# Will this change to a Trainium2 kernel pass its check?

The kernel runs 3 model parts in a row (bertb, ebf, cerebras) on the 8 cores of one Trainium2 chip. It is written with Tile and Bass and kept as a source tree under src/, which a build step joins into one file. The check builds it, runs it in the instruction-level simulator with the race detector on, and compares the outputs with a reference. The source before the change passes.

## The change

~~~diff
--- a/src/common/stream.py
+++ b/src/common/stream.py
@@ -8,7 +8,6 @@
     halves: list
     done: int
     third: tuple = ()
-    offset: int = 0
 def by_chunks(source, k):
     rows = slice(None)
     return [((rows, slice(0, k)), source[:, 0:k]), ((rows, slice(k, None)), source[:, k:])]
@@ -20,15 +19,11 @@
     after: int
     third: tuple
 def place(arena, units):
-    out, ring = {}, []
+    out = {}
     for u, unit in enumerate(units):
         assert len(unit.halves) == 2, unit.name
-        after = 0
-        if not unit.offset:
-            after = ring[-N_SLOT].done if len(ring) >= N_SLOT else 0
-            ring.append(unit)
-        offset = unit.offset or BASE + (len(ring) - 1) % N_SLOT * SLOT
-        out[unit.name] = Placed(unit.name, arena.place(unit.name, unit.shape, BF16, offset), u, unit.halves, after, unit.third)
+        t = arena.place(unit.name, unit.shape, BF16, BASE + u % N_SLOT * SLOT)
+        out[unit.name] = Placed(unit.name, t, u, unit.halves, units[u - N_SLOT].done if u >= N_SLOT else 0, unit.third)
     return out
 def load(nc, s, units):
     for p in units:
--- a/src/ebf/attend.py
+++ b/src/ebf/attend.py
@@ -68,7 +68,7 @@
     tables.load(k, tables.LOG_EXP)
     k.nc.scalar.wait_ge(k.s.pool, n.pool)
     exponential(k, n, 0)
-def emit(k, n, diagonals):
+def emit(k, n):
     nc, s, att, t = k.nc, k.s, k.s.att, k.t
     for h in range(HEADS):
         if h + 1 < HEADS:
@@ -78,11 +78,11 @@
         if h == 0:
             nc.tensor.wait_ge(s.dve, n.dve - 9)
         elif h == 1:
-            conv.taps(k, n.pe, n.dve, diagonals[0], 0, 7)
+            conv.taps(k, n.pe, n.dve, 0, 7)
         elif h == 3:
-            conv.taps(k, n.pe + 2, n.dve + 1, diagonals[1], 1, 7)
+            conv.taps(k, n.pe + 2, n.dve + 1, 1, 7)
         elif h == 5:
-            conv.taps(k, n.pe + 3, n.dve + 2, diagonals[2], 2, 7)
+            conv.taps(k, n.pe + 3, n.dve + 2, 2, 7)
         elif h == 7:
             conv.project(k, n.pe + 4, n.dve + 3, 0, 7)
         turn(k, n, h)
--- a/src/ebf/conv.py
+++ b/src/ebf/conv.py
@@ -3,10 +3,9 @@
 from src.common.types import ALU
 from src.common.vec import column
 from src.ebf.config import MID, NEAR, TAPS
-def taps(k, pe, dve, pool, g, bank):
+def taps(k, pe, dve, g, bank):
     nc, s, t = k.nc, k.s, k.t
     nc.tensor.wait_ge(s.dve, dve)
-    nc.tensor.wait_ge(s.pool, pool)
     for c in range(4 * g, 4 * g + 4):
         u = t["uT"][:, c, :].rearrange("p (g q) -> p g q", g=3)
         op = accumulate(nc, k.arena.bank(bank, 128, MID, MID * (c % 4)), [(t["dg7"][:, c, j, :], u[:, :, j : j + NEAR]) for j in range(TAPS)])
--- a/src/ebf/merge.py
+++ b/src/ebf/merge.py
@@ -44,7 +44,6 @@
     nc, s, t = k.nc, k.s, k.t
     nc.tensor.wait_ge(s.dve, n.dve)
     nc.tensor.wait_ge(s.act, n.act)
-    nc.tensor.wait_ge(s.pool, n.pool)
     for b in range(2):
         ps = pair(k.arena, 4, 128)[:, b]
         part = slice(384 * b, 384 * b + 384)
@@ -62,6 +61,7 @@
         else:
             nc.vector.wait_ge(s.pe, n.pe + g + 1)
             nc.vector.tensor_copy(out, k.arena.bank(g, 128, 4 * OWN).rearrange("p (c q) -> p c q", c=4)).then_inc(s.dve, 1)
+    nc.tensor.wait_ge(s.pool, n.pool)
     tables.load(k, tables.SILU)
     for i in range(2):
         stream.arrived(nc.tensor, s, k.u[f"ebf_merge{i}"])
--- a/src/ebf/plan.py
+++ b/src/ebf/plan.py
@@ -68,11 +68,11 @@
         window = lambda q: bass.AP(pbpad, pid * -32 + (736 - 256 * (2 - q) + 6 * b * PB), [[1, 40], [PB, 6], [1, D]])
         parts = [(slice(40 * q, 40 * q + 40), window(q)) for q in range(3)]
         return Unit(f"ebf_bias{b}", [LOC, 6, D], parts[0:2], PE_ATTEND + 2 + 4 * b, parts[2])
-    part = lambda b, done, offset=0: Unit(f"ebf_in{b}", [128, 6, D], by_chunks(w("in", D * b, D * b + D), 3), PE_GATE + done, (), offset)
+    part = lambda b, done: Unit(f"ebf_in{b}", [128, 6, D], by_chunks(w("in", D * b, D * b + D), 3), PE_GATE + done)
     out = [
-        Unit("ebf_k", [128, 6, D], by_chunks(w("k", 0, D), 3), PE_KEYS + 7, (), A.DIAG),
-        Unit("ebf_v", [128, 6, D], by_chunks(w("v", 0, D), 3), PE_GATE, (), A.DIAG + A.SLOT),
-        part(2, 6, A.DIAG + 2 * A.SLOT), part(3, 12), bias(0), part(0, 19), part(1, 26),
+        Unit("ebf_k", [128, 6, D], by_chunks(w("k", 0, D), 3), PE_KEYS + 7),
+        Unit("ebf_v", [128, 6, D], by_chunks(w("v", 0, D), 3), PE_GATE),
+        part(2, 6), part(3, 12), bias(0), part(0, 19), part(1, 26),
         Unit("ebf_q", [128, 6, D], by_chunks(w("q", 0, D), 3), PE_SCALE),
         bias(1),
     ]
--- a/src/ebf/taps.py
+++ b/src/ebf/taps.py
@@ -1,22 +1,17 @@
 from src.common.types import ALU
 from src.common.vec import column
 from src.ebf.config import LOC, OWN, own
-from src.ebf.plan import PE_GATE
-def gate(k, n, lo, hi):
-    k.nc.gpsimd.wait_ge(k.s.pe, PE_GATE + 6)
-    k.nc.gpsimd.wait_ge(k.s.pool, n.pool)
-    diagonals(k, "dg7", column("ebf_taps"), 7, lo, hi)
-    return n._replace(pool=n.pool + hi - lo)
+def gate(k, n):
+    b_q = k.t["vec"][:, column("ebf_b_q") : column("ebf_b_q") + 6]
+    k.nc.vector.tensor_scalar(b_q, b_q, 0.125, None, ALU.mult).then_inc(k.s.dve, 1)
+    diagonals(k, "dg7", column("ebf_taps"), 7)
+    return n._replace(dve=n.dve + 13)
 def merge(k, n):
     mid = k.t["vec"][:, column("ebf_merge_taps") + 12 : column("ebf_merge_taps") + 24]
-    k.nc.gpsimd.tensor_scalar(mid, mid, 1.0, None, ALU.add).then_inc(k.s.pool, 1)
-    k.nc.gpsimd.wait_ge(k.s.pool, n.pool + 1)
-    diagonals(k, "dg3", column("ebf_merge_taps"), 3, 0, 12)
-    return n._replace(pool=n.pool + 13)
-def query_bias(k, n):
-    b_q = k.t["vec"][:, column("ebf_b_q") : column("ebf_b_q") + 6]
-    k.nc.vector.tensor_scalar(b_q, b_q, 0.125, None, ALU.mult).then_inc(k.s.dve, 1)
-    return n._replace(dve=n.dve + 1)
+    k.nc.vector.tensor_scalar(mid, mid, 1.0, None, ALU.add).then_inc(k.s.dve, 1)
+    k.nc.vector.wait_ge(k.s.dve, n.dve + 1)
+    diagonals(k, "dg3", column("ebf_merge_taps"), 3)
+    return n._replace(dve=n.dve + 13)
 def select(k, n):
     k.nc.gpsimd.memset(k.t["ones_f"][:], 1.0).then_inc(k.s.pool, 1)
     for name, first in (("sel", OWN), ("ha_own", OWN), ("qT", LOC)):
@@ -34,10 +29,10 @@
     for name in ("mT", "hid1T"):
         k.nc.gpsimd.memset(k.t[name][:, :, OWN:], 0.0).then_inc(k.s.pool, 1)
     return n._replace(pool=n.pool + 2)
-def diagonals(k, out, first, taps, lo, hi):
+def diagonals(k, out, first, taps):
     t, shape = k.t, [128, taps, 128]
-    for c in range(lo, hi):
+    for c in range(12):
         tap = t["vec"][:, first + c : first + c + 12 * (taps - 1) + 1 : 12]
         eye = t["ident"][:].unsqueeze(1).broadcast_to(shape)
-        k.nc.gpsimd.tensor_tensor(t[out][:, c], eye, tap.unsqueeze(2).broadcast_to(shape), ALU.mult).then_inc(k.s.pool, 1)
+        k.nc.vector.tensor_tensor(t[out][:, c], eye, tap.unsqueeze(2).broadcast_to(shape), ALU.mult).then_inc(k.s.dve, 1)
 
--- a/src/schedule.py
+++ b/src/schedule.py
@@ -55,11 +55,10 @@
     stream.load(nc, s, early[:6])
     load.rows_sync(k)
     load.own_sync(k, pid)
-    stream.load(nc, s, early[6:10])
+    stream.load(nc, s, early[6:])
     vec.load(nc, s, k.ins, t["vec_rows"])
     cer_load.columns(k, pid)
     ebf_load.position_bias(k)
-    stream.load(nc, s, early[10:])
     n = project.frames(k, n)
     n = project.emit(k, n)
     n = project.half_of_b(k, n)
@@ -79,7 +78,8 @@
     n = norms.norm_a(k, n)
     exchange.grant(k, "kv_free", pe=projected)
     normed = n.dve
-    n = taps.query_bias(k, n)
+    n = taps.gate(k, n)
+    n = taps.merge(k, n)
     before_up = n
     ffn.up(k, n, normed)
     n = ffn.down(k, before_up)
@@ -92,8 +92,6 @@
     n = taps.prob_rows(k, n)
     n = norms.norm_m0(k, n, bertb_plan.PE_END)
     exchange.grant(k, "hand_free", dve=n.dve)
-    n = taps.gate(k, n, 0, 4)
-    first = n.pool
     n = gate.up(k, n)
     n = ebf_project.queries(k, n)
     queries = n
@@ -101,10 +99,7 @@
     ebf_attend.begin(k, queries._replace(pe=n.pe))
     n = gate.gains(k, n)
     n = taps.late_pads(k, n)
-    rest = n.pool
-    n = taps.gate(k, n, 4, 12)
-    n = taps.merge(k, n)
-    n = ebf_attend.emit(k, n, (first, rest + 4, rest + 8))
+    n = ebf_attend.emit(k, n)
     output.send(k, n)
     n = cer_load.zero(k, n)
     cer_load.rows(k, n, pid)
~~~

## Review

The diff drops Unit.offset, so ebf_k, ebf_v and ebf_in2 leave A.DIAG and join the common slot ring, and it moves the dg7 and dg3 builds from gpsimd to the vector engine. This look at src/common/stream.py, the first file of the diff, asks how units get their slots, what each load waits for, and on which queues it goes.

~~~text
$ cat -n src/common/stream.py | sed -n '1,65p'
1	from typing import NamedTuple
2	from src.common.arena import BASE, N_SLOT, SLOT
3	from src.common.sems import N_LOAD
4	from src.common.types import BF16
5	class Unit(NamedTuple):
6	    name: str
7	    shape: list
8	    halves: list
9	    done: int
10	    third: tuple = ()
11	    offset: int = 0
12	def by_chunks(source, k):
13	    rows = slice(None)
14	    return [((rows, slice(0, k)), source[:, 0:k]), ((rows, slice(k, None)), source[:, k:])]
15	class Placed(NamedTuple):
16	    name: str
17	    tensor: object
18	    number: int
19	    halves: list
20	    after: int
21	    third: tuple
22	def place(arena, units):
23	    out, ring = {}, []
24	    for u, unit in enumerate(units):
25	        assert len(unit.halves) == 2, unit.name
26	        after = 0
27	        if not unit.offset:
28	            after = ring[-N_SLOT].done if len(ring) >= N_SLOT else 0
29	            ring.append(unit)
30	        offset = unit.offset or BASE + (len(ring) - 1) % N_SLOT * SLOT
31	        out[unit.name] = Placed(unit.name, arena.place(unit.name, unit.shape, BF16, offset), u, unit.halves, after, unit.third)
32	    return out
33	def load(nc, s, units):
34	    for p in units:
35	        if p.after:
36	            nc.sync.wait_ge(s.pe, p.after)
37	        if p.number >= N_LOAD:
38	            nc.sync.wait_ge(s.load[p.number % N_LOAD], 32 * (p.number // N_LOAD))
39	        for index, source in p.halves:
40	            nc.sync.dma_start(out=p.tensor[index], in_=source).then_inc(s.load[p.number % N_LOAD], 16)
41	        if p.third:
42	            nc.sync.dma_start(out=p.tensor[p.third[0]], in_=p.third[1]).then_inc(s.first[p.name], 16)
43	def arrived(engine, s, p):
44	    engine.wait_ge(s.load[p.number % N_LOAD], 32 * (p.number // N_LOAD + 1))
45	    if p.third:
46	        engine.wait_ge(s.first[p.name], 16)
~~~

stream.py showed it: lines 28-37 give a ring unit the slot of the unit N_SLOT earlier, and nc.sync waits in program order on s.pe for that unit's done (line 36) before the load. The diff merges early[6:10] and early[10:] ahead of vec.load in src/schedule.py. Which loads now stand ahead of vec.load, and where do the moved taps calls fall?

~~~text
$ cat -n src/schedule.py | sed -n '28,107p'
28	        t = early | late
29	        shapes = {"y0": [1280, 768], "y1": [768, 768], "y1_all": [256, 768], "xpad": [264, 768], "pbpad": [12, ebf_plan.PB]}
30	        dram = {name: nc.dram_tensor(f"{name}_rows", shape, BF16) for name, shape in shapes.items()}
31	        k = Kernel(nc, sems.alloc(tc), t, {}, arena, ins, dram)
32	        d0, d1 = k.s.done
33	        first = [x[:] for x in early.values()] + [arena.psum[:]] + [dram[x][:] for x in ("y1", "y1_all", "xpad", "pbpad")]
34	        with tc.tile_critical(name="bertb_ebf", done={(d0, 1): [dram["y0"][:]], (d0, 2): first}):
35	            first_loads(k)
36	            pid = nc.sync.partition_id()
37	            k.u.update(stream.place(arena, bertb_plan.units(ins) + ebf_plan.units(ins, dram["pbpad"], pid) + cer_plan.units(ins, pid)))
38	            first += [u.tensor[:] for u in k.u.values()]
39	            n = bertb(k, pid)
40	            n = ebf(k, n, pid)
41	        store(nc, tc, pid, [(outs[0][:, :], dram["y0"][:, :])])
42	        last = [x[:] for name, x in late.items() if name != "y2_all0"] + [t[name][:] for name in cer_plan.FROM_BEFORE]
43	        last += [u.tensor[:] for u in k.u.values() if u.name.startswith("cerebras")] + [arena.psum[:], dram["y1_all"][:]]
44	        with tc.tile_critical(name="cerebras", done={(d1, 1): [dram["y1"][:]], (d1, 2): [t["y2_all0"][:]], (d1, 3): last}):
45	            cerebras(k, n, pid)
46	        pairs = [(outs[2][128 * i : 128 * i + 128, :], t[f"y2_all{i}"][:]) for i in range(2)]
47	        store(nc, tc, pid, [(outs[1][:, :], dram["y1"][:, :])] + pairs)
48	def first_loads(k):
49	    consts.load_id(k.nc, k.s, k.t)
50	    load.first(k)
51	def bertb(k, pid):
52	    nc, s, t = k.nc, k.s, k.t
53	    n = consts.emit(nc, s, Counts(), k.arena, t)
54	    early = [u for u in k.u.values() if not u.after]
55	    stream.load(nc, s, early[:6])
56	    load.rows_sync(k)
57	    load.own_sync(k, pid)
58	    stream.load(nc, s, early[6:10])
59	    vec.load(nc, s, k.ins, t["vec_rows"])
60	    cer_load.columns(k, pid)
61	    ebf_load.position_bias(k)
62	    stream.load(nc, s, early[10:])
63	    n = project.frames(k, n)
64	    n = project.emit(k, n)
65	    n = project.half_of_b(k, n)
66	    n = attend_order.emit(k, n)
67	    n = ffn.pads(k, n)
68	    n = mix.send_segs(k, n)
69	    n = mix.send_rest(k, n)
70	    padded = n.pool
71	    n = ffn.zero_rows(k, n)
72	    load.late_sync(k)
73	    ebf_load.rows(k, n.pool)
74	    ffn.residual(k)
75	    n = vec.transpose(nc, s, n, k.arena, t["vec_rows"], t["ident"], t["vec"], 4)
76	    n = ffn.project(k, n, padded)
77	    stream.load(nc, s, [u for u in k.u.values() if 0 < u.after <= ebf_plan.PE_ATTEND])
78	    projected = n.pe
79	    n = norms.norm_a(k, n)
80	    exchange.grant(k, "kv_free", pe=projected)
81	    normed = n.dve
82	    n = taps.query_bias(k, n)
83	    before_up = n
84	    ffn.up(k, n, normed)
85	    n = ffn.down(k, before_up)
86	    n = norms.norm_m1(k, n, bertb_plan.PE_DOWN + 1)
87	    return taps.select(k, n)
88	def ebf(k, n, pid):
89	    n = norm_in.emit(k, n)
90	    n = ebf_project.keys_values(k, n)
91	    ebf_project.send(k, n)
92	    n = taps.prob_rows(k, n)
93	    n = norms.norm_m0(k, n, bertb_plan.PE_END)
94	    exchange.grant(k, "hand_free", dve=n.dve)
95	    n = taps.gate(k, n, 0, 4)
96	    first = n.pool
97	    n = gate.up(k, n)
98	    n = ebf_project.queries(k, n)
99	    queries = n
100	    n = gate.scale(k, n)
101	    ebf_attend.begin(k, queries._replace(pe=n.pe))
102	    n = gate.gains(k, n)
103	    n = taps.late_pads(k, n)
104	    rest = n.pool
105	    n = taps.gate(k, n, 4, 12)
106	    n = taps.merge(k, n)
107	    n = ebf_attend.emit(k, n, (first, rest + 4, rest + 8))
~~~

schedule.py showed it: every unit with after equal to zero is now loaded by line 58, ahead of vec.load, and the diagonals now run after norm_a (line 79), ahead of ffn.up. Both dg7 and dg3 are thus written much earlier. Following N_SLOT, DIAG, dg7 and dg3 from the diff: where are these bytes placed, and which other tiles share them?

~~~text
$ grep -rnE 'N_SLOT|\bSLOT\b|\bBASE\b|DIAG|dg7|dg3|N_LOAD|PE_[A-Z]+ *=|PE_[A-Z]+, ' src
src/ebf/merge.py:56:            op = accumulate(nc, k.arena.bank(g, 128, OWN, OWN * (c % 4)), [(t["dg3"][:, c, j, :], x[:, :, j : j + 32]) for j in range(3)])
src/ebf/plan.py:7:PE_NORM = before.PE_END
src/ebf/plan.py:8:PE_KEYS = PE_NORM + 2
src/ebf/plan.py:9:PE_GATE = PE_KEYS + 8
src/ebf/plan.py:10:PE_QUERIES = PE_GATE + 26
src/ebf/plan.py:11:PE_SCALE = PE_QUERIES + 6
src/ebf/plan.py:12:PE_ATTEND = PE_SCALE + 1
src/ebf/plan.py:13:PE_PROJECT = PE_ATTEND + 6
src/ebf/plan.py:14:PE_MERGE = PE_PROJECT + 9
src/ebf/plan.py:16:PE_UP = PE_NORM_M + 3
src/ebf/plan.py:17:PE_DOWN = PE_UP + 12
src/ebf/plan.py:18:PE_HAND = PE_DOWN + 1
src/ebf/plan.py:19:PE_END = PE_HAND + 2
src/ebf/plan.py:23:    diagonals = A.table(arena, A.DIAG, A.WORK, [("dg7", [128, 12, 7, 128], BF16, 0), ("dg3", [128, 12, 3, 128], BF16, 21504)])
src/ebf/plan.py:73:        Unit("ebf_k", [128, 6, D], by_chunks(w("k", 0, D), 3), PE_KEYS + 7, (), A.DIAG),
src/ebf/plan.py:74:        Unit("ebf_v", [128, 6, D], by_chunks(w("v", 0, D), 3), PE_GATE, (), A.DIAG + A.SLOT),
src/ebf/plan.py:75:        part(2, 6, A.DIAG + 2 * A.SLOT), part(3, 12), bias(0), part(0, 19), part(1, 26),
src/ebf/conv.py:12:        op = accumulate(nc, k.arena.bank(bank, 128, MID, MID * (c % 4)), [(t["dg7"][:, c, j, :], u[:, :, j : j + NEAR]) for j in range(TAPS)])
src/ebf/taps.py:8:    diagonals(k, "dg7", column("ebf_taps"), 7, lo, hi)
src/ebf/taps.py:14:    diagonals(k, "dg3", column("ebf_merge_taps"), 3, 0, 12)
src/common/arena.py:2:BASE = 16512
src/common/arena.py:3:SLOT = 9216
src/common/arena.py:4:N_SLOT = 11
src/common/arena.py:5:CONST = BASE + N_SLOT * SLOT
src/common/arena.py:7:DIAG = CONST + CONST_BYTES
src/common/arena.py:8:DIAG_BYTES = 30720
src/common/arena.py:9:WORK = DIAG + DIAG_BYTES
src/common/arena.py:15:        stack.enter_context(nc.sbuf_tensor("slab", [128, END - BASE], U8))
src/common/arena.py:19:        assert BASE <= offset and offset % 32 == 0, (name, offset)
src/common/stream.py:2:from src.common.arena import BASE, N_SLOT, SLOT
src/common/stream.py:3:from src.common.sems import N_LOAD
src/common/stream.py:28:            after = ring[-N_SLOT].done if len(ring) >= N_SLOT else 0
src/common/stream.py:30:        offset = unit.offset or BASE + (len(ring) - 1) % N_SLOT * SLOT
src/common/stream.py:37:        if p.number >= N_LOAD:
src/common/stream.py:38:            nc.sync.wait_ge(s.load[p.number % N_LOAD], 32 * (p.number // N_LOAD))
src/common/stream.py:40:            nc.sync.dma_start(out=p.tensor[index], in_=source).then_inc(s.load[p.number % N_LOAD], 16)
src/common/stream.py:44:    engine.wait_ge(s.load[p.number % N_LOAD], 32 * (p.number // N_LOAD + 1))
src/common/consts.py:6:        arena, A.CONST, A.DIAG,
src/common/sems.py:2:N_LOAD = 8
src/common/sems.py:26:        load=tuple(new(f"load{i}") for i in range(N_LOAD)),
(47 lines in all)
~~~

The grep places dg7 and dg3 at A.DIAG in src/ebf/plan.py line 23 and N_SLOT is 11 in src/common/arena.py line 4. Lines 73-75 of plan.py also list ebf_k, ebf_v and ebf_in2 from A.DIAG on, which the diff moves to the ring; the range of consts.py line 6 ends at DIAG. This look at plan.py asks what else is placed near DIAG, and what the full ordered unit list and done values are.

~~~text
$ cat -n src/ebf/plan.py | sed -n '1,80p'
1	from concourse import bass
2	from src.bertb import plan as before
3	from src.common import arena as A
4	from src.common.stream import Unit, by_chunks
5	from src.common.types import BF16, F32
6	from src.ebf.config import D, LOC, MID, OWN
7	PE_NORM = before.PE_END
8	PE_KEYS = PE_NORM + 2
9	PE_GATE = PE_KEYS + 8
10	PE_QUERIES = PE_GATE + 26
11	PE_SCALE = PE_QUERIES + 6
12	PE_ATTEND = PE_SCALE + 1
13	PE_PROJECT = PE_ATTEND + 6
14	PE_MERGE = PE_PROJECT + 9
15	PE_NORM_M = PE_MERGE + 4
16	PE_UP = PE_NORM_M + 3
17	PE_DOWN = PE_UP + 12
18	PE_HAND = PE_DOWN + 1
19	PE_END = PE_HAND + 2
20	B_V, B_MERGE, B_DOWN = 0, 768, 1536
21	PB = 1552
22	def tensors(arena):
23	    diagonals = A.table(arena, A.DIAG, A.WORK, [("dg7", [128, 12, 7, 128], BF16, 0), ("dg3", [128, 12, 3, 128], BF16, 21504)])
24	    return diagonals | A.table(
25	        arena, A.WORK, A.END,
26	        [
27	            ("rows1", [128, 2304], BF16, 0),
28	            ("mixn", [128, D], BF16, 4608),
29	            ("mixT1", [128, 6, LOC], BF16, 6144),
30	            ("aT", [128, 12, LOC], BF16, 9632),
31	            ("uT", [128, 12, LOC], BF16, 12512),
32	            ("cT", [128, 12, LOC], BF16, 15392),
33	            ("sq", [128, 12, LOC], BF16, 18272),
34	            ("mean_g", [128, LOC], F32, 21152),
35	            ("var_g", [LOC, 2], F32, 21632),
36	            ("diag_g", [LOC, LOC], F32, 27840),
37	            ("gated", [128, 12, MID], BF16, 22112),
38	            ("pairT", [128, 12, MID], BF16, 24576),
39	            ("mT", [128, 12, 128], BF16, 15392),
40	            ("ones_f", [128, 128], F32, 74592),
41	            ("prob", [128, 2, D], BF16, 29344),
42	            ("probT", [128, 2, 6, 128], BF16, 32416),
43	            ("key_all", [128, 8, 6, OWN], BF16, 35648),
44	            ("value_all", [128, 6, D], BF16, 44864),
45	            ("xhat", [LOC, D], BF16, 54080),
46	            ("haT", [128, 6, LOC], BF16, 55616),
47	            ("hgT", [128, 6, LOC], BF16, 57056),
48	            ("key_own", [128, 6, OWN], BF16, 58496),
49	            ("value_own", [OWN, D], BF16, 59648),
50	            ("qT", [128, 6, 128], BF16, 61184),
51	            ("x2", [OWN, D], BF16, 65792),
52	            ("xhat2", [OWN, D], BF16, 67328),
53	            ("h2T", [128, 6, OWN], BF16, 68864),
54	            ("hid1T", [128, 12, 128], BF16, 18464),
55	            ("y1", [OWN, D], BF16, 61184),
56	            ("hand_all", [128, 8, 6, 32], BF16, 62720),
57	            ("max_sum", [LOC, 24], F32, 28320),
58	            ("sel", [LOC, 128], BF16, 74336),
59	            ("ha_own", [128, 6, 128], BF16, 68672),
60	            ("xhat3", [32, D], BF16, 54080),
61	            ("hand_own", [128, 6, 32], BF16, 58496),
62	        ],
63	    )
64	def units(ins, pbpad, pid):
65	    w = lambda name, c0, c1: ins[f"ebf_w_{name}"][:, c0:c1].rearrange("(k p) n -> p k n", p=128)
66	    rows = lambda name, r0, r1: ins[f"ebf_w_{name}"][r0:r1, :].rearrange("(k p) n -> p k n", p=128)
67	    def bias(b):
68	        window = lambda q: bass.AP(pbpad, pid * -32 + (736 - 256 * (2 - q) + 6 * b * PB), [[1, 40], [PB, 6], [1, D]])
69	        parts = [(slice(40 * q, 40 * q + 40), window(q)) for q in range(3)]
70	        return Unit(f"ebf_bias{b}", [LOC, 6, D], parts[0:2], PE_ATTEND + 2 + 4 * b, parts[2])
71	    part = lambda b, done, offset=0: Unit(f"ebf_in{b}", [128, 6, D], by_chunks(w("in", D * b, D * b + D), 3), PE_GATE + done, (), offset)
72	    out = [
73	        Unit("ebf_k", [128, 6, D], by_chunks(w("k", 0, D), 3), PE_KEYS + 7, (), A.DIAG),
74	        Unit("ebf_v", [128, 6, D], by_chunks(w("v", 0, D), 3), PE_GATE, (), A.DIAG + A.SLOT),
75	        part(2, 6, A.DIAG + 2 * A.SLOT), part(3, 12), bias(0), part(0, 19), part(1, 26),
76	        Unit("ebf_q", [128, 6, D], by_chunks(w("q", 0, D), 3), PE_SCALE),
77	        bias(1),
78	    ]
79	    for b in range(2):
80	        out.append(Unit(f"ebf_out{b}", [128, 6, D], by_chunks(rows("out", D * b, D * b + D), 3), PE_PROJECT + 3))
~~~

The same grep left the units of bertb_plan unprinted, though schedule.py line 37 puts them ahead of the ebf units and so they set the ring position of ebf_k. Following bertb_plan and Unit from schedule.py: how many units precede ebf_k, in which order, and with which done expression is each declared?

~~~text
$ grep -rnE 'Unit\(|def units|PE_[A-Z_0-9]+ = |A\.table\(|A\.(WORK|CONST|END)' src
src/ebf/plan.py:7:PE_NORM = before.PE_END
src/ebf/plan.py:8:PE_KEYS = PE_NORM + 2
src/ebf/plan.py:9:PE_GATE = PE_KEYS + 8
src/ebf/plan.py:10:PE_QUERIES = PE_GATE + 26
src/ebf/plan.py:11:PE_SCALE = PE_QUERIES + 6
src/ebf/plan.py:12:PE_ATTEND = PE_SCALE + 1
src/ebf/plan.py:13:PE_PROJECT = PE_ATTEND + 6
src/ebf/plan.py:14:PE_MERGE = PE_PROJECT + 9
src/ebf/plan.py:15:PE_NORM_M = PE_MERGE + 4
src/ebf/plan.py:16:PE_UP = PE_NORM_M + 3
src/ebf/plan.py:17:PE_DOWN = PE_UP + 12
src/ebf/plan.py:18:PE_HAND = PE_DOWN + 1
src/ebf/plan.py:19:PE_END = PE_HAND + 2
src/ebf/plan.py:23:    diagonals = A.table(arena, A.DIAG, A.WORK, [("dg7", [128, 12, 7, 128], BF16, 0), ("dg3", [128, 12, 3, 128], BF16, 21504)])
src/ebf/plan.py:24:    return diagonals | A.table(
src/ebf/plan.py:25:        arena, A.WORK, A.END,
src/ebf/plan.py:64:def units(ins, pbpad, pid):
src/ebf/plan.py:70:        return Unit(f"ebf_bias{b}", [LOC, 6, D], parts[0:2], PE_ATTEND + 2 + 4 * b, parts[2])
src/ebf/plan.py:71:    part = lambda b, done, offset=0: Unit(f"ebf_in{b}", [128, 6, D], by_chunks(w("in", D * b, D * b + D), 3), PE_GATE + done, (), offset)
src/ebf/plan.py:73:        Unit("ebf_k", [128, 6, D], by_chunks(w("k", 0, D), 3), PE_KEYS + 7, (), A.DIAG),
src/ebf/plan.py:74:        Unit("ebf_v", [128, 6, D], by_chunks(w("v", 0, D), 3), PE_GATE, (), A.DIAG + A.SLOT),
src/ebf/plan.py:76:        Unit("ebf_q", [128, 6, D], by_chunks(w("q", 0, D), 3), PE_SCALE),
src/ebf/plan.py:80:        out.append(Unit(f"ebf_out{b}", [128, 6, D], by_chunks(rows("out", D * b, D * b + D), 3), PE_PROJECT + 3))
src/ebf/plan.py:81:    out.append(Unit("ebf_o", [128, 6, D], by_chunks(w("o", 0, D), 3), PE_MERGE))
src/ebf/plan.py:83:        out.append(Unit(f"ebf_merge{b}", [128, 6, D], by_chunks(rows("merge", D * b, D * b + D), 3), PE_NORM_M))
src/ebf/plan.py:85:        out.append(Unit(f"ebf_up{b}", [128, 6, D], by_chunks(w("mup", D * b, D * b + D), 3), PE_UP + 6 * b + 6))
src/ebf/plan.py:87:        out.append(Unit(f"ebf_down{b}", [128, 6, D], by_chunks(rows("mdown", D * b, D * b + D), 3), PE_HAND))
src/common/stream.py:5:class Unit(NamedTuple):
src/common/consts.py:5:    return A.table(
src/common/consts.py:6:        arena, A.CONST, A.DIAG,
src/cerebras/plan.py:7:PE_PROJECT = before.PE_END
src/cerebras/plan.py:8:PE_ATTEND = PE_PROJECT + 6
src/cerebras/plan.py:9:PE_OUT = PE_ATTEND + 9
src/cerebras/plan.py:10:PE_NORM = PE_OUT + 2
src/cerebras/plan.py:11:PE_SUM = PE_NORM + 24
src/cerebras/plan.py:12:PE_END = PE_SUM + 2
src/cerebras/plan.py:16:    return A.table(
src/cerebras/plan.py:17:        arena, A.WORK, A.END,
src/cerebras/plan.py:25:    return A.table(
src/cerebras/plan.py:26:        arena, A.WORK, A.END,
(52 lines in all)
~~~

plan.py lines 23-78 and the grep show DIAG holding dg7 and dg3 to its end, with the ebf order ebf_k, ebf_v, in2, in3, bias0, in0, in1, q, bias1, out. Bertb_plan's list is cut off. Following the import at plan.py line 2 into src/bertb/plan.py: how many units come first and with which done, and do its tensors reach DIAG?

~~~text
$ cat -n src/bertb/plan.py | sed -n '1,80p'
1	from concourse import bass
2	from src.bertb.config import D, HALF, LOC, T, WIDE
3	from src.common import arena as A
4	from src.common.stream import Unit, by_chunks
5	from src.common.types import BF16, F32
6	PAD = T + 8
7	def tensors(arena):
8	    first = [
9	        ("xs", [128, 10, D], BF16, 0),
10	        ("xT", [128, 6, PAD], BF16, 15360),
11	        ("wkqv", [128, 3, 6, 192], BF16, 30816),
12	        ("ka", [128, T], BF16, 42336),
13	        ("kb", [128, T], BF16, 44896),
14	        ("qa", [128, T], BF16, 47456),
15	        ("qbn", [64, PAD], BF16, 50016),
16	        ("qb", [128, 8 * HALF], BF16, 52608),
17	        ("vab", [128, 10, 2, 128], BF16, 54080),
18	        ("recv", [128, 8, WIDE], BF16, 59200),
19	        ("rows0", [128, 2112], BF16, 62272),
20	        ("own", [120, 2, D], BF16, 67136),
21	        ("gm_bm", [120, 2, D], BF16, 70208),
22	        ("pm", [128, 12], F32, 73280),
23	        ("nm", [128, 16], BF16, 73344),
24	        ("y0a", [128, 384], BF16, 73568),
25	        ("y0b", [120, D], BF16, 75104),
26	    ]
27	    over_xs = [
28	        ("pt", [128, 4, 512], BF16, 0),
29	        ("mixa", [64, PAD], BF16, 4096),
30	        ("send", [128, 8, LOC], BF16, 6688),
31	        ("rinv", [64, 512], F32, 9632),
32	        ("kept", [64, 2, 480], F32, 11680),
33	    ]
34	    ffn = [
35	        ("zhat0", [128, 384], BF16, 15392),
36	        ("zhat1", [120, D], BF16, 16896),
37	        ("x1T", [128, 6, WIDE], BF16, 18432),
38	        ("hidT", [128, 24, WIDE], BF16, 20736),
39	        ("tmp0", [128, 384], F32, 15392),
40	        ("gm_bm0", [128, 2, 384], BF16, 33024),
41	        ("tmp1", [120, D], F32, 29952),
42	    ]
43	    return A.table(arena, A.WORK, A.END, first + over_xs + ffn)
44	PE_PROJECT, PE_ATTEND, PE_VEC, PE_OUT, PE_NORM, PE_UP, PE_DOWN, PE_END = 1, 17, 20, 23, 25, 29, 53, 58
45	ATT = {"sc": 48, "mx": 48, "nm": 16, "rw": 16, "rc": 5, "st": 50, "ex": 50, "av": 50, "mv": 5}
46	B_KQV, B_O, B_DOWN = 0, 576, 1344
47	def units(ins):
48	    wo, up, down = ins["bertb_w_o"], ins["bertb_w_up"], ins["bertb_w_down"]
49	    lo, hi = slice(0, 64), slice(64, 128)
50	    out = []
51	    for h in range(2):
52	        a = bass.AP(wo, 128 * h * D, [[D, 64], [192 * D, 4], [1, D]])
53	        b = bass.AP(wo, 64 * D, [[D, 64], [192 * D, 4], [1, D]])
54	        out.append(Unit(f"bertb_wo{h}", [128, 4, D], [(lo, a), (hi, b)], PE_NORM))
55	    for b in range(4):
56	        src = up[:, 768 * b : 768 * b + 768].rearrange("(k p) n -> p k n", p=128)
57	        out.append(Unit(f"bertb_up{b}", [128, 6, 768], by_chunks(src, 3), PE_UP + 6 * b + 6))
58	    for b in range(4):
59	        src = down[768 * b : 768 * b + 768, :].rearrange("(k p) n -> p k n", p=128)
60	        out.append(Unit(f"bertb_down{b}", [128, 6, D], by_chunks(src, 3), PE_DOWN + b + 2))
61	    return out
~~~

bertb/plan.py lines 50-60 give 10 units, so ebf_k is 10, v 11, in2 12, and its tensors start at WORK. Hazards to settle: early vec and ident reads, pool waits dropped from conv.taps, done counts of ebf_k, v and in2 used for reuse, and the sync queue. Does late_pads in src/ebf/taps.py wait by itself?

~~~text
$ cat -n src/ebf/taps.py | sed -n '1,43p'
1	from src.common.types import ALU
2	from src.common.vec import column
3	from src.ebf.config import LOC, OWN, own
4	from src.ebf.plan import PE_GATE
5	def gate(k, n, lo, hi):
6	    k.nc.gpsimd.wait_ge(k.s.pe, PE_GATE + 6)
7	    k.nc.gpsimd.wait_ge(k.s.pool, n.pool)
8	    diagonals(k, "dg7", column("ebf_taps"), 7, lo, hi)
9	    return n._replace(pool=n.pool + hi - lo)
10	def merge(k, n):
11	    mid = k.t["vec"][:, column("ebf_merge_taps") + 12 : column("ebf_merge_taps") + 24]
12	    k.nc.gpsimd.tensor_scalar(mid, mid, 1.0, None, ALU.add).then_inc(k.s.pool, 1)
13	    k.nc.gpsimd.wait_ge(k.s.pool, n.pool + 1)
14	    diagonals(k, "dg3", column("ebf_merge_taps"), 3, 0, 12)
15	    return n._replace(pool=n.pool + 13)
16	def query_bias(k, n):
17	    b_q = k.t["vec"][:, column("ebf_b_q") : column("ebf_b_q") + 6]
18	    k.nc.vector.tensor_scalar(b_q, b_q, 0.125, None, ALU.mult).then_inc(k.s.dve, 1)
19	    return n._replace(dve=n.dve + 1)
20	def select(k, n):
21	    k.nc.gpsimd.memset(k.t["ones_f"][:], 1.0).then_inc(k.s.pool, 1)
22	    for name, first in (("sel", OWN), ("ha_own", OWN), ("qT", LOC)):
23	        k.nc.gpsimd.memset(k.t[name][..., first:], 0.0).then_inc(k.s.pool, 1)
24	    k.nc.gpsimd.wait_ge(k.s.pool, n.pool + 4)
25	    k.nc.gpsimd.tensor_copy(k.t["sel"][:, 0:OWN].rearrange("p (g q) -> p g q", g=3), own(k.t["ident"][0:LOC, 0:LOC])).then_inc(k.s.pool, 1)
26	    return n._replace(pool=n.pool + 5)
27	def prob_rows(k, n):
28	    k.nc.gpsimd.wait_ge(k.s.pool, n.pool)
29	    k.nc.gpsimd.memset(k.t["prob"][96:128], 0.0).then_inc(k.s.pool, 1)
30	    k.nc.gpsimd.wait_ge(k.s.pool, n.pool + 1)
31	    return n._replace(pool=n.pool + 1)
32	def late_pads(k, n):
33	    k.nc.gpsimd.wait_ge(k.s.dve, n.dve)
34	    for name in ("mT", "hid1T"):
35	        k.nc.gpsimd.memset(k.t[name][:, :, OWN:], 0.0).then_inc(k.s.pool, 1)
36	    return n._replace(pool=n.pool + 2)
37	def diagonals(k, out, first, taps, lo, hi):
38	    t, shape = k.t, [128, taps, 128]
39	    for c in range(lo, hi):
40	        tap = t["vec"][:, first + c : first + c + 12 * (taps - 1) + 1 : 12]
41	        eye = t["ident"][:].unsqueeze(1).broadcast_to(shape)
42	        k.nc.gpsimd.tensor_tensor(t[out][:, c], eye, tap.unsqueeze(2).broadcast_to(shape), ALU.mult).then_inc(k.s.pool, 1)
~~~

The earlier hazard list includes reuse of the slots of ebf_k and ebf_v on their done counts PE_KEYS + 7 and PE_GATE from plan.py lines 73-74, which now release them to ebf_o and ebf_merge0. Following keys_values from schedule.py line 90: which matmul is the last to read each unit, and which PE count does it raise?

~~~text
$ cat -n src/ebf/project.py | sed -n '1,70p'
1	from src.common import exchange, stream
2	from src.common.mm import accumulate, cols, pair
3	from src.common.types import ACT, ALU
4	from src.common.vec import column
5	from src.ebf.config import D, LOC, OWN, own
6	from src.ebf.plan import B_V
7	KEY_DONE = (2, 1, 3, 2, 5, 3)
8	KEY_PE = (1, 2, 3, 5, 6, 7)
9	VALUE_PE = (4, 8)
10	def keys_values(k, n):
11	    nc, s, t = k.nc, k.s, k.t
12	    out, src = t["ha_own"][:, :, 0:OWN].rearrange("p c (g q) -> p c g q", g=3), t["haT"][:].rearrange("p c (g q) -> p c g q", g=3)
13	    nc.vector.wait_ge(s.dve, n.dve - 3)
14	    nc.vector.wait_ge(s.act, n.act - 3)
15	    nc.vector.tensor_copy(out, src[:, :, :, 4:36]).then_inc(s.dve, 1)
16	    stream.arrived(nc.tensor, s, k.u["ebf_k"])
17	    nc.tensor.wait_ge(s.dve, n.dve - 3)
18	    nc.tensor.wait_ge(s.act, n.act - 3)
19	    for half in range(2):
20	        for m in range(3 * half, 3 * half + 3):
21	            key(k, n, m)
22	        value(k, n, half)
23	    return n._replace(pe=n.pe + 8, dve=n.dve + 5, act=n.act + 4)
24	def key(k, n, m):
25	    nc, s, t = k.nc, k.s, k.t
26	    bias = cols(t["vec"], column("ebf_b_k"), 6)[m]
27	    engine, count = (s.act, n.act) if m % 2 else (s.dve, n.dve)
28	    ps, w = k.arena.bank(2 + m % 2, 128, LOC), k.u["ebf_k"].tensor
29	    free = (engine, count + KEY_DONE[m - 2]) if m >= 2 else None
30	    accumulate(nc, ps, [(w[:, c, 128 * m : 128 * m + 128], t["haT"][:, c, :]) for c in range(6)], after=free).then_inc(s.pe, 1)
31	    dst = t["key_own"][:, m, :].rearrange("p (g q) -> p g q", g=3)
32	    if m % 2:
33	        nc.scalar.wait_ge(s.pe, n.pe + KEY_PE[m])
34	        nc.scalar.activation(out=dst, in_=own(ps), func=ACT.Identity, bias=bias).then_inc(s.act, 1)
35	    else:
36	        nc.vector.wait_ge(s.pe, n.pe + KEY_PE[m])
37	        nc.vector.tensor_scalar(dst, own(ps), bias, None, ALU.add).then_inc(s.dve, 1)
38	def value(k, n, b):
39	    nc, s, t = k.nc, k.s, k.t
40	    w = k.u["ebf_v"]
41	    if b == 0:
42	        stream.arrived(nc.tensor, s, w)
43	        nc.tensor.wait_ge(s.first["row1"], 48)
44	        nc.tensor.wait_ge(s.dve, n.dve + 1)
45	        nc.tensor.wait_ge(s.pool, n.pool)
46	    ps, part = pair(k.arena, 6, 128)[:, b], slice(384 * b, 384 * b + 384)
47	    accumulate(nc, ps, [(t["ones"][:, 0:128], t["rows1"][:, B_V + 384 * b : B_V + 384 * b + 384])], stop=False)
48	    accumulate(nc, ps, [(t["ha_own"][:, c, :], w.tensor[:, c, part]) for c in range(6)], start=False).then_inc(s.pe, 1)
49	    dst, src = t["value_own"][:, part], pair(k.arena, 6, OWN)[:, b]
50	    if b:
51	        nc.scalar.wait_ge(s.pe, n.pe + VALUE_PE[b])
52	        nc.scalar.copy(dst, src).then_inc(s.act, 1)
53	    else:
54	        nc.vector.wait_ge(s.pe, n.pe + VALUE_PE[b])
55	        nc.vector.tensor_copy(dst, src).then_inc(s.dve, 1)
56	def send(k, n):
57	    nc, s, t = k.nc, k.s, k.t
58	    nc.gpsimd.wait_ge(s.tx, 48)
59	    exchange.granted(k, "kv_free")
60	    for i in range(2):
61	        nc.gpsimd.wait_ge(s.dve, n.dve - 2 + 2 * i)
62	        nc.gpsimd.wait_ge(s.act, n.act - 3 + 2 * i)
63	        part = slice(3 * i, 3 * i + 3)
64	        to, mine = t["key_all"][:, :, part].rearrange("p r m q -> p r (m q)"), t["key_own"][:, part].rearrange("p m q -> p (m q)")
65	        exchange.gather(k, to, mine, f"key{i}", "R p f -> S p R f")
66	        nc.gpsimd.wait_ge(s.act if i else s.dve, n.act if i else n.dve - 1)
67	        part = slice(384 * i, 384 * i + 384)
68	        exchange.gather(k, t["value_all"][:, :, part], t["value_own"][:, part], f"val{i}", "R (g i) f -> S (R i) g f", g=6)
69	def queries(k, n):
70	    nc, s, t = k.nc, k.s, k.t
~~~

The diff's dg7 and dg3 builds read t vec and t ident on the vector engine right after norm_a, much earlier than the gpsimd builds did, while vec.transpose stands at schedule.py line 75. Following t["vec"] and t["ident"] from the diff: which lines write or read them in src, and which engine and wait guard the writes?

~~~text
$ grep -rnE 'def transpose|t\["ident"\]|t\["vec"\]|"ident"|"vec"|ident\[|nc\.vector\.tensor_copy\(vec|transpose\(.*vec|s\.id\b' src
src/ebf/norm_in.py:13:    transpose.to_psum(nc, s, k.arena, t["xhat"], t["ident"], LOC, (0, 1))
src/ebf/norm_in.py:18:        gain, bias = cols(t["vec"], column(g), 6), cols(t["vec"], column(b), 6)
src/ebf/hand.py:21:        op = nc.tensor.transpose(k.arena.bank16(0, 128, m, m * c), t["xhat3"][:, 128 * c : 128 * c + 128], t["ident"][0:m, 0:m])
src/ebf/mlp.py:19:    transpose.to_psum(nc, s, k.arena, t["xhat2"], t["ident"], OWN, (0, 1))
src/ebf/mlp.py:21:    gain, bias = cols(t["vec"], column("ebf_g_m"), 6), cols(t["vec"], column("ebf_b_m"), 6)
src/ebf/mlp.py:29:    bias = cols(t["vec"], column("ebf_b_mup"), 12)
src/ebf/mlp.py:46:        accumulate(nc, ps, [(t["ident"][0:OWN, :], t["x2"][:, part])], stop=False)
src/ebf/project.py:26:    bias = cols(t["vec"], column("ebf_b_k"), 6)[m]
src/ebf/project.py:73:    bias = cols(t["vec"], column("ebf_b_q"), 6)
src/ebf/merge.py:11:    bias = cols(t["vec"], column("ebf_b_o"), 6)
src/ebf/merge.py:14:        op = nc.tensor.transpose(k.arena.bank16(c // 3, 128, LOC, LOC * (c % 3)), t["mixn"][0:LOC, 128 * c : 128 * c + 128], t["ident"][0:LOC, 0:LOC])
src/ebf/gate.py:10:    bias = cols(t["vec"], column("ebf_b_in"), 24)
src/ebf/gate.py:54:    nc.vector.tensor_scalar(t["diag_g"][:], t["ident"][0:LOC, 0:LOC], t["var_g"][:, 1:2], None, ALU.mult).then_inc(s.dve, 1)
src/ebf/gate.py:65:    gain, bias = cols(t["vec"], column("ebf_g_s"), 12), cols(t["vec"], column("ebf_b_s"), 12)
src/ebf/conv.py:21:    bias = cols(t["vec"], column("ebf_b_out"), 6)
src/ebf/taps.py:11:    mid = k.t["vec"][:, column("ebf_merge_taps") + 12 : column("ebf_merge_taps") + 24]
src/ebf/taps.py:17:    b_q = k.t["vec"][:, column("ebf_b_q") : column("ebf_b_q") + 6]
src/ebf/taps.py:25:    k.nc.gpsimd.tensor_copy(k.t["sel"][:, 0:OWN].rearrange("p (g q) -> p g q", g=3), own(k.t["ident"][0:LOC, 0:LOC])).then_inc(k.s.pool, 1)
src/ebf/taps.py:40:        tap = t["vec"][:, first + c : first + c + 12 * (taps - 1) + 1 : 12]
src/ebf/taps.py:41:        eye = t["ident"][:].unsqueeze(1).broadcast_to(shape)
src/ebf/attend.py:43:        op = nc.tensor.transpose(k.arena.bank16(4 + h % 2, 128, 128, 128 * g), t["prob"][:, h % 2, 128 * g : 128 * g + 128], t["ident"][:])
src/schedule.py:75:    n = vec.transpose(nc, s, n, k.arena, t["vec_rows"], t["ident"], t["vec"], 4)
src/common/mm.py:9:        k.nc.tensor.matmul(k.arena.bank(bank, 128, 512), k.t["ident"][:], k.t["ones"][:], start=True, stop=True)
src/common/transpose.py:4:        op = nc.tensor.transpose(arena.bank16(banks[k // 3], 128, m, m * (k % 3)), x[0:m, 128 * k : 128 * k + 128], ident[0:m, 0:m])
src/common/consts.py:8:            ("ident", [128, 128], BF16, 0),
src/common/consts.py:11:            ("vec", [128, 384], F32, 1536),
src/common/consts.py:27:    nc.gpsimd.memset(t["ident"][:], 0.0).then_inc(s.pool, 1)
src/common/consts.py:30:    for name, base, step, width in (("ident", 0, -1, 128), ("flip", -119, 1, 128)):
src/common/sems.py:18:FIRST = ("pid", "wk", "wq", "wv", "x0", "x1", "x2", "x3", "x4", "vec", "row", "rows0", "xpad", "own", "bcast", "bcast0", "pbpad", "row1", "row2", "vec2", "xs2", "ebf_bias0", "ebf_bias1")
src/common/vec.py:24:                s.first["vec"], 16
src/common/vec.py:26:def transpose(nc, s, n, arena, rows, ident, vec, bank):
src/common/vec.py:27:    nc.tensor.wait_ge(s.first["vec"], 16 * N_DMA)
src/common/vec.py:30:        nc.tensor.transpose(arena.bank16(bank, 128, 128, 128 * i), rows[:, i, :], ident[:]).then_inc(s.pe, 1)
src/common/vec.py:32:    nc.vector.tensor_copy(vec[:], arena.bank16(bank, 128, 384)).then_inc(s.dve, 1)
src/cerebras/mlp.py:27:    gain, bias = cols(t["vec"], column("cerebras_g_m"), 12), cols(t["vec"], column("cerebras_b_m"), 12)
src/cerebras/mlp.py:32:        op = nc.tensor.transpose(src(c), t["xhat4"][:, i, 128 * c : 128 * c + 128], t["ident"][:])
src/cerebras/mlp.py:45:    bias = cols(t["vec"], column("cerebras_b_up"), 6)
src/cerebras/mlp.py:97:    accumulate(nc, ps, [(t["ident"][:], t["row_own"][:, i, 0:COLS]), bias], stop=False)
src/cerebras/mlp.py:100:    accumulate(nc, ps, [(t["ident"][:], t["sum_all"][:, r, i, :]) for r in range(8)], start=False).then_inc(s.pe, 1)
src/cerebras/project.py:6:def transposed(k, name, bank):
(56 lines in all)
~~~

Late_pads waits itself on s.dve (taps.py line 33); key 5 raises n.pe + 7 and value 1 n.pe + 8 (project.py lines 8-9), matching plan.py; vec is written by the vector engine (vec.py line 32), and query_bias already read it on vector right after norm_a. In2, done at PE_GATE + 6, now frees its slot for ebf_merge1. In gate.up, src/ebf/gate.py, which count follows its last read, and which waits use pool?

~~~text
$ cat -n src/ebf/gate.py | sed -n '1,62p'
1	from src.common import hidden, stream
2	from src.common.mm import accumulate, cols
3	from src.common.types import ACT, ALU
4	from src.common.vec import column
5	from src.ebf.config import CH, EPS, LOC
6	ORDER = tuple(range(12, 24)) + tuple(range(12))
7	SUM_AT, VAR_AT = 13, 20
8	def up(k, n):
9	    nc, s, t = k.nc, k.s, k.t
10	    bias = cols(t["vec"], column("ebf_b_in"), 24)
11	    for i, h in enumerate(ORDER):
12	        if i == SUM_AT:
13	            sum_channels(k, n)
14	            center(k, n)
15	        if i == VAR_AT:
16	            variance(k, n)
17	        w = k.u[f"ebf_in{h // 6}"]
18	        if h % 6 == 0:
19	            stream.arrived(nc.tensor, s, w)
20	        if i < 4:
21	            nc.tensor.wait_ge(s.dve, n.dve - 6)
22	            nc.tensor.wait_ge(s.act, n.act)
23	        ps, free = k.arena.bank(i % 4, 128, LOC), (s.act, n.act + i - 3) if i >= 4 else None
24	        weights = lambda c: w.tensor[:, c, 128 * (h % 6) : 128 * (h % 6) + 128]
25	        dst = t["uT"][:, h - 12, :] if h >= 12 else t["aT"][:, h, :]
26	        pairs, pe = [(weights(c), t["hgT"][:, c, :]) for c in range(6)], n.pe + i + 1 + (i >= SUM_AT) + (i >= VAR_AT)
27	        hidden.chunk(k, ps, pairs, free, pe, dst, ACT.Gelu_apprx_tanh, bias[h])
28	    return n._replace(pe=n.pe + 26, act=n.act + 24, dve=n.dve + 5, pool=n.pool + 1)
29	def sum_channels(k, n):
30	    k.nc.tensor.wait_ge(k.s.act, n.act + 12)
31	    k.nc.tensor.wait_ge(k.s.dve, n.dve)
32	    ones = k.t["ones"][:, 0:128]
33	    accumulate(k.nc, k.arena.bank(4, 128, LOC), [(ones, k.t["uT"][:, c, :]) for c in range(12)]).then_inc(k.s.pe, 1)
34	def everywhere(stat):
35	    return stat.unsqueeze(1).broadcast_to([128, 12, LOC])
36	def center(k, n):
37	    nc, s, t = k.nc, k.s, k.t
38	    nc.vector.wait_ge(s.pe, n.pe + SUM_AT + 1)
39	    nc.vector.tensor_scalar(t["mean_g"][:], k.arena.bank(4, 128, LOC), 1.0 / CH, None, ALU.mult).then_inc(s.dve, 1)
40	    nc.vector.wait_ge(s.dve, n.dve + 1)
41	    nc.vector.tensor_tensor(t["cT"][:], t["uT"][:], everywhere(t["mean_g"][:]), ALU.subtract).then_inc(s.dve, 1)
42	    nc.vector.wait_ge(s.dve, n.dve + 2)
43	    nc.vector.tensor_tensor(t["sq"][:], t["cT"][:], t["cT"][:], ALU.mult).then_inc(s.dve, 1)
44	def variance(k, n):
45	    nc, s, t = k.nc, k.s, k.t
46	    nc.tensor.wait_ge(s.dve, n.dve + 3)
47	    var = k.arena.bank(5, LOC, 1)
48	    accumulate(nc, var, [(t["sq"][:, c, :], t["ones"][:, 0:1]) for c in range(12)]).then_inc(s.pe, 1)
49	    nc.vector.wait_ge(s.pe, n.pe + VAR_AT + 2)
50	    nc.vector.tensor_scalar(t["var_g"][:, 0:1], var, 1.0 / CH, EPS, ALU.mult, ALU.add).then_inc(s.dve, 1)
51	    nc.gpsimd.wait_ge(s.dve, n.dve + 4)
52	    nc.gpsimd.tensor_tensor(t["var_g"][:, 1:2], t["var_g"][:, 0:1], t["par"][0:LOC, 4:5], ALU.pow).then_inc(s.pool, 1)
53	    nc.vector.wait_ge(s.pool, n.pool + 1)
54	    nc.vector.tensor_scalar(t["diag_g"][:], t["ident"][0:LOC, 0:LOC], t["var_g"][:, 1:2], None, ALU.mult).then_inc(s.dve, 1)
55	def scale(k, n):
56	    nc, s, t = k.nc, k.s, k.t
57	    nc.tensor.wait_ge(s.dve, n.dve)
58	    rstd = k.arena.bank(4, 128, LOC)
59	    accumulate(nc, rstd, [(t["ones_f"][0:LOC, :], t["diag_g"][:])]).then_inc(s.pe, 1)
60	    nc.vector.wait_ge(s.pe, n.pe + 1)
61	    nc.vector.tensor_tensor(t["cT"][:], t["cT"][:], everywhere(rstd), ALU.mult).then_inc(s.dve, 1)
62	    return n._replace(pe=n.pe + 1, dve=n.dve + 1)
~~~

gate.py line 6 runs chunks 12-17, the in2 ones, first with PE counts n.pe + 1 to n.pe + 6, so PE_GATE + 6 is right; sum_channels makes PE wait for uT on s.act (line 30). Its pool wait (line 53) is relative. Following ffn.up and down in schedule.py after the 25 added vector increments: which waits in src/bertb/ffn.py use an offset of n.dve?

~~~text
$ grep -rnE 'def |n\.dve|normed|s\.dve|s\.pool|n\.pool|after=|bank\(' src/bertb/ffn.py
9:def halves(k, i, bank):
12:    return [k.arena.bank(bank, 64, 384, row0=64 * b) for b in range(2)]
13:def pads(k, n):
16:        k.nc.gpsimd.memset(k.t[name][:, :, LOC:], 0.0).then_inc(k.s.pool, 1)
17:    return n._replace(pool=n.pool + 3)
18:def zero_rows(k, n):
19:    k.nc.gpsimd.memset(k.t["rows1"][:], 0.0).then_inc(k.s.pool, 1)
20:    return n._replace(pool=n.pool + 1)
21:def residual(k):
32:def project(k, n, pool):
37:    nc.tensor.wait_ge(s.pool, pool)
49:def up(k, n, dve):
52:    nc.tensor.wait_ge(s.dve, dve)
58:        ps, free = k.arena.bank(h % 4, 128, LOC), (s.act, n.act + h - 3) if h >= 4 else None
63:def down(k, n):
~~~

ffn.py shows no n.dve offset: ffn.up waits on its dve argument (line 52), which is normed, taken before the added increments; so that count stays right. One open point is the pool wait that the diff moves down in src/ebf/merge.py. What do the PE reads before the new position use, and does the dg3 read at line 56 keep a vector wait?

~~~text
$ cat -n src/ebf/merge.py | sed -n '36,88p'
36	            nc.vector.wait_ge(s.pe, pe)
37	            nc.vector.tensor_scalar(dst, ps, bias[m], None, ALU.add).then_inc(s.dve, 1)
38	    nc.vector.wait_ge(s.dve, n.dve + 7)
39	    nc.vector.wait_ge(s.act, n.act + 4)
40	    for side, edge in ((2, slice(0, 1)), (3, slice(MID - 1, MID))):
41	        nc.vector.tensor_scalar(t["pairT"][:, :, edge], t["pairT"][:, :, edge], t["par"][:, side : side + 1], None, ALU.mult).then_inc(s.dve, 1)
42	    return n._replace(pe=n.pe + 9, dve=n.dve + 9, act=n.act + 4)
43	def emit(k, n):
44	    nc, s, t = k.nc, k.s, k.t
45	    nc.tensor.wait_ge(s.dve, n.dve)
46	    nc.tensor.wait_ge(s.act, n.act)
47	    nc.tensor.wait_ge(s.pool, n.pool)
48	    for b in range(2):
49	        ps = pair(k.arena, 4, 128)[:, b]
50	        part = slice(384 * b, 384 * b + 384)
51	        accumulate(nc, ps, [(t["sel"][:], t["y0b"][:, part])], stop=False)
52	        accumulate(nc, ps, [(t["ones"][:, 0:128], t["rows1"][:, B_MERGE + 384 * b : B_MERGE + 384 * b + 384])], start=False, stop=False)
53	    for g in range(3):
54	        for c in range(4 * g, 4 * g + 4):
55	            x = t["pairT"][:, c, :].rearrange("p (g q) -> p g q", g=3)
56	            op = accumulate(nc, k.arena.bank(g, 128, OWN, OWN * (c % 4)), [(t["dg3"][:, c, j, :], x[:, :, j : j + 32]) for j in range(3)])
57	        op.then_inc(s.pe, 1)
58	        out = t["mT"][:, 4 * g : 4 * g + 4, 0:OWN]
59	        if g % 2:
60	            nc.scalar.wait_ge(s.pe, n.pe + g + 1)
61	            nc.scalar.copy(out, k.arena.bank(g, 128, 4 * OWN).rearrange("p (c q) -> p c q", c=4)).then_inc(s.act, 1)
62	        else:
63	            nc.vector.wait_ge(s.pe, n.pe + g + 1)
64	            nc.vector.tensor_copy(out, k.arena.bank(g, 128, 4 * OWN).rearrange("p (c q) -> p c q", c=4)).then_inc(s.dve, 1)
65	    tables.load(k, tables.SILU)
66	    for i in range(2):
67	        stream.arrived(nc.tensor, s, k.u[f"ebf_merge{i}"])
68	    for c in range(12):
69	        if c % 4 == 0:
70	            nc.tensor.wait_ge(s.act if c == 4 else s.dve, n.act + 1 if c == 4 else n.dve + 1 + c // 8)
71	        w = k.u[f"ebf_merge{c // 6}"].tensor[:, c % 6]
72	        for b in range(2):
73	            op = accumulate(nc, pair(k.arena, 4, 128)[:, b], [(t["mT"][:, c, :], w[:, 384 * b : 384 * b + 384])], start=False, stop=c == 11)
74	    op.then_inc(s.pe, 1)
75	    return n._replace(pe=n.pe + 4, dve=n.dve + 2, act=n.act + 1)
~~~

merge.py line 45 keeps the vector wait that now covers dg3, and the mT pads are read at line 73, after the moved pool wait; lines 48-64 read no mT pads. What stays unread is the way the race detector compares the interleaved pad and body of mT. The run on the changed kernel is to show which outcome holds.

## Verdict

1. The change puts ebf_k, ebf_v and ebf_in2 into the slot ring, and builds dg7 and dg3 on vector after norm_a instead of on gpsimd.
2. DIAG: formerly three weights lay there until PE_GATE + 6. Now plan.py line 23 places dg7 and dg3 there; consts end at DIAG, and bertb, ebf and cerebras tables start at WORK. Closed.
3. Slots: ebf_k is unit 10, free at slot 10; v and in2 follow wo0 and wo1. Their own done counts now release slots: project.py lines 8-9 give +7 and +8, gate.py lines 6 and 26 give +6, matching plan.py. Closed.
4. Sync: unit numbers are unchanged; units 8-10 wait only for loads 0-2, ahead of vec.load. From unit 24 on, unit u - 11 is the same predecessor as before, so schedule.py line 77 already waited for in0 and in1 counts. Closed.
5. Sources: vec is written by vector (vec.py line 32) and ident by gpsimd; norm_a's vector waits on s.dve and s.pool stand ahead of the new reads, as they did of query_bias; dg3 waits for its added ones. ffn.up waits for normed, taken earlier. Closed.
6. Lost pool waits: conv.taps keeps s.dve, late_pads waits for s.dve itself. Closed.
7. Heaviest risk: merge.py lines 61 and 64 write mT[0:OWN] no longer ordered with the late_pads memset of mT[OWN:]. The elements are disjoint, and the pads are read at line 73 after the pool wait. The detector's handling of interleaved ranges was not read; weighed as likely harmless.

Forecast: passes.

## The check

~~~text
tile_stack_bertb_ebf_cerebras.py: 48 modules, 2161 lines
Relative error of output 0 in the simulator: 3.541e-03
Relative error of output 1 in the simulator: 5.658e-03
Relative error of output 2 in the simulator: 6.468e-03
1 passed
~~~

## What the pass rests on

The printed run passed, with relative errors 3.541e-03, 5.658e-03 and 6.468e-03, so the interleaved pads of mT raised nothing. The weights in2 now share a slot with ebf_merge1, and gate.py lines 6 and 26 put their last read, chunk 17, at PE_GATE + 6. Does the run fail when the slot is released one count early?

The done count of ebf_in2, PE_GATE + 6, guards its ring slot: stream.py makes nc.sync wait for it on s.pe before ebf_merge1 is loaded there, eleven units later. With 5, the wait is met after chunk 16, while PE has still to read the columns of chunk 17. The wait for ebf_merge0, at PE_GATE, stands ahead on the queue and is lower. No printed line adds another order, so the load and the chunk 17 reads should be unordered.

~~~diff
--- a/src/ebf/plan.py
+++ b/src/ebf/plan.py
@@ -72,7 +72,7 @@
     out = [
         Unit("ebf_k", [128, 6, D], by_chunks(w("k", 0, D), 3), PE_KEYS + 7),
         Unit("ebf_v", [128, 6, D], by_chunks(w("v", 0, D), 3), PE_GATE),
-        part(2, 6), part(3, 12), bias(0), part(0, 19), part(1, 26),
+        part(2, 5), part(3, 12), bias(0), part(0, 19), part(1, 26),
         Unit("ebf_q", [128, 6, D], by_chunks(w("q", 0, D), 3), PE_SCALE),
         bias(1),
     ]
~~~

Data race: the build passes, then the race detector likely raises RaceCondition in the run, between the ebf_merge1 load on the sync queue and the PE reads of ebf_in2 in chunk 17.

~~~text
tile_stack_bertb_ebf_cerebras.py: 48 modules, 2161 lines
E   concourse.bass_interp.WorkerRaceCondition: Worker process crashed during simulation: 1 (exit code 1), 2 (exit code 1), 3 (exit code 1), 4 (exit code 1), 5 (exit code 1), 6 (exit code 1), 7 (exit code 1), 8 (exit code 1)
E   Worker 1 raised bass_rust.RaceCondition: Single-core race (core 0)
E   WRITE(timed_kernel/ebf_merge1_239) without proper synchronization with prior op READ(timed_kernel/ebf_in2_228) which is PE instruction #768, but this WRITE is only synchronized with PE instructions through #767. The current op is SDMA packets on HWDGE queue of SP (qSPDynamicHW) engines 0,1,2,3,4,5,6,7,8,9,10,11,12,13,14,15 (#106 on engine 0).
E   Prior Instruction I-1992 :  PE Matmult wait:S[act]>=66 out=[dt.float32@psum_set+512:[[4096, 128], [1, 120]]] in=[dt.bfloat16@timed_kernel/hgT_155_set:[[720, 128], [1, 120]], dt.bfloat16@timed_kernel/ebf_in2_228_set+640:[[4608, 128], [1, 128]]] start_tensor_calc=True stop_tensor_calc=False tile_size=(128, 128) tile_position=(0, 0)  layer=timed_kernel
E   Current Instruction I-1311 :  SP DMACopy wait:S[load7]>=64 out=[dt.bfloat16@timed_kernel/ebf_merge1_239_set:[[4608, 128], [768, 3], [1, 768]]] in=[dt.bfloat16@ebf_w_merge_set+589824:[[768, 128], [98304, 3], [1, 768]]] queue=qSPDynamicHW mode=Copy oob_is_err=True cce_op=AluOpType.bypass single_packet=False ant_dge_precooked=True  update:S[load7]+=16 layer=timed_kernel
E   Prior READ AP: PhysicalAccessPattern(ap=[[4608, 128], [1, 128]], offset=640, dtype=dt.bfloat16, dynamic_ap_info=None, memref='timed_kernel/ebf_in2_228', memsetref='timed_kernel/ebf_in2_228_set', shape_register=None, bass_ap=None)
E   Current WRITE AP: PhysicalAccessPattern(ap=[[4608, 128], [768, 3], [1, 768]], offset=0, dtype=dt.bfloat16, dynamic_ap_info=None, memref='timed_kernel/ebf_merge1_239', memsetref='timed_kernel/ebf_merge1_239_set', shape_register=None, bass_ap=None)
E   Shadow view of prior READ:1292
E   Shadow view of current WRITE:761
E   Prior Instruction Traceback:
E     File "test_sim_stack_bertb_ebf_cerebras.py", line 1161, in test_tile_stack_bertb_ebf_cerebras
E       _rtest()
E     File "test_sim_stack_bertb_ebf_cerebras.py", line 867, in test_tile_stack_bertb_ebf_cerebras
E       _ret = tile_stack_bertb_ebf_cerebras_kernel(tc, ins, outs)
E     File "src/main.py:15, in tile_stack_bertb_ebf_cerebras_kernel
E       schedule__run(tc, ins, outs)
E     File "src/schedule.py:40, in schedule__run
E       n = schedule__ebf(k, n, pid)
E     File "src/schedule.py:95, in schedule__ebf
E       n = ebf_gate__up(k, n)
E     File "src/ebf/gate.py:27, in ebf_gate__up
E       common_hidden__chunk(k, ps, pairs, free, pe, dst, common_types__ACT.Gelu_apprx_tanh, bias[h])
E     File "src/common/hidden.py:4, in common_hidden__chunk
E       common_mm__accumulate(nc, ps, pairs, after=free).then_inc(s.pe, 1)
E     File "src/common/mm.py:3, in common_mm__accumulate
E       op = nc.tensor.matmul(out, lhsT, rhs, start=start and i == 0, stop=stop and i == len(pairs) - 1)
E   Current Instruction Traceback:
E     File "test_sim_stack_bertb_ebf_cerebras.py", line 1161, in test_tile_stack_bertb_ebf_cerebras
E       _rtest()
E     File "test_sim_stack_bertb_ebf_cerebras.py", line 867, in test_tile_stack_bertb_ebf_cerebras
E       _ret = tile_stack_bertb_ebf_cerebras_kernel(tc, ins, outs)
E     File "src/main.py:15, in tile_stack_bertb_ebf_cerebras_kernel
E       schedule__run(tc, ins, outs)
E     File "src/schedule.py:39, in schedule__run
E       n = schedule__bertb(k, pid)
E     File "src/schedule.py:76, in schedule__bertb
E       common_stream__load(nc, s, [u for u in k.u.values() if 0 < u.after <= ebf_plan__PE_ATTEND])
E     File "src/common/stream.py:35, in common_stream__load
E       nc.sync.dma_start(out=p.tensor[index], in_=source).then_inc(s.load[p.number % common_sems__N_LOAD], 16)
E   caused by RuntimeError: in instruction I-1311: OpDebugInfo(OpDebugInfoData { op_name: None, tensorizer_id: None, filename: Some("tile_stack_bertb_ebf_cerebras.py"), lineno: Some(273), bass_funcname: Some("common_stream__load"), kernel_name: Some("test_tile_stack_bertb_ebf_cerebras:timed_kernel"), 
E   (The other workers' errors are in this exception's `raised`, and on stderr.)
1 failed
~~~

## Why

In the changed kernel ebf_k, ebf_v and ebf_in2 leave A.DIAG, so dg7 and dg3 no longer overwrite them. src/common/stream.py gives ebf_merge1 the ring slot of ebf_in2, and nc.sync waits for s.pe to reach PE_GATE + 6 before loading it; src/ebf/gate.py runs the six ebf_in2 chunks first, so that count follows their last read. This kernel passed; with PE_GATE + 5 the race detector raised RaceCondition between the ebf_merge1 write and a PE read of ebf_in2. The runs do not isolate the other done counts, the vector builds or the pool waits.

In these runs, overwriting the bytes of ebf_in2 held when nc.sync waited before ebf_merge1 for the PE count of the last ebf_in2 read, and failed when nc.sync waited for one count less.

Read before the verdict: src/common/stream.py:1-65, src/schedule.py:28-107, src/ebf/plan.py:1-80, src/bertb/plan.py:1-80, src/ebf/taps.py:1-43, src/ebf/project.py:1-70, src/ebf/gate.py:1-62, src/ebf/merge.py:36-88.
